# Will this change to a Trainium2 kernel pass its check?

The kernel runs 3 model parts in a row (fastc, vitl, phimoe) on the 8 cores of one Trainium2 chip. It is written with Tile and Bass and kept as a source tree under src/, which a build step joins into one file. The check builds it, runs it in the instruction-level simulator with the race detector on, and compares the outputs with a reference. The source before the change passes.

## The change

~~~diff
--- a/src/common/exchange.py
+++ b/src/common/exchange.py
@@ -1,5 +1,6 @@
 from contextlib import contextmanager
 from concourse import mybir
+from src.common.engines import whole
 from src.common.names import EVERYONE
 class Opened:
     def __init__(self, cc):
@@ -13,11 +14,12 @@
 def opened(m, outs, sends, stream=None):
     with m.tc.collective(replica_groups=EVERYONE, shared_outs=outs, sems=sends, stream=stream) as cc:
         yield Opened(cc)
-def everyone(m, moves, stream=None):
-    with opened(m, [out for out, *_ in moves], len(moves), stream) as cc:
+def aside(m, behind, *moves):
+    with opened(m, [out for out, *_ in moves], len(moves), "aside") as cc:
+        m.nc.gpsimd.keepalive_nop([m.nc.gpsimd.lower_ap(whole(t)) for t in behind])
         cc.send(*moves)
 def in_written_order(m):
-    return m.tc.manual_schedule(engines={mybir.EngineType.Pool})
+    return m.tc.manual_schedule(engines={mybir.EngineType.Pool, mybir.EngineType.SP})
 def to_all(out, src, pattern, **sizes):
     return out, src, "repeat", pattern, sizes or None
 def swap(out, src, pattern, **sizes):
--- a/src/fastc/attend.py
+++ b/src/fastc/attend.py
@@ -1,6 +1,6 @@
 from src.common.attention import Attention
 from src.common.engines import section
-from src.common.exchange import everyone, swap
+from src.common.exchange import swap
 from src.common.warm import keep_warm
 from src.fastc.config import GROUPS, HALO, OWN, ROWS, WINDOW
 from src.fastc.plan import ORDER, ROW_TILES
@@ -40,6 +40,6 @@
         done.act = [f.qT, f.rinv, m.const.half, *f.PT, *m.arena.pairs[2:]]
         done.dve = [f.part, f.top, f.rinv, f.mix_send, m.arena.pairs[0], m.arena.pairs[1], m.arena.pairs[3]]
         done.pool = [f.kT, f.rest, *f.PT]
-def to_owners(m, f):
-    everyone(m, [swap(f.mix_got[:, :, :].rearrange("p g (r c) -> p g r c", c=64), f.mix_send[:, :, :, :], "R p S g c -> S p g R c")])
+def to_owners(f):
+    return swap(f.mix_got[:, :, :].rearrange("p g (r c) -> p g r c", c=64), f.mix_send[:, :, :, :], "R p S g c -> S p g R c")
 
--- a/src/fastc/final.py
+++ b/src/fastc/final.py
@@ -1,5 +1,5 @@
 from src.common.engines import section
-from src.common.exchange import everyone, to_all
+from src.common.exchange import to_all
 from src.common.names import ALU
 from src.common.norms import normalize
 from src.fastc.config import EPS, GROUPS, HALO, OWN, ROWS
@@ -28,9 +28,9 @@
         done.act = [f.hT, m.arena.pairs[3]]
         done.dve = [f.x, f.y0, s.stats, s.mv, s.rstd, s.xn, f.hT, *f.bc.values(), v.bias, v.bv2, v.cols.cols, m.arena.pairs[1], m.arena.pairs[3]]
         done.pool = [s.rstd, s.mv, m.const.half]
-def to_next(m, f, v):
-    everyone(m, [to_all(v.c_all[:, :, :].rearrange("p k (r t) -> p k r t", t=OWN), f.hT[:, :, HALO : HALO + OWN], "R p k t -> S p k R t")])
-def to_rows(m, f, y0_all):
+def to_next(f, v):
+    return to_all(v.c_all[:, :, :].rearrange("p k (r t) -> p k r t", t=OWN), f.hT[:, :, HALO : HALO + OWN], "R p k t -> S p k R t")
+def to_rows(f, y0_all):
     rows = y0_all[:, :].rearrange("(r g p) f -> g r p f", g=2, p=80)
-    everyone(m, [to_all(rows[0], f.y0[HALO:ROWS, 0, :], "R p f -> S R p f"), to_all(rows[1], f.y0[0:80, 1, :], "R p f -> S R p f")], stream="rows")
+    return to_all(rows[0], f.y0[HALO:ROWS, 0, :], "R p f -> S R p f"), to_all(rows[1], f.y0[0:80, 1, :], "R p f -> S R p f")
 
--- a/src/fastc/qkv.py
+++ b/src/fastc/qkv.py
@@ -1,5 +1,5 @@
 from src.common.engines import Banks, section
-from src.common.exchange import in_written_order, opened, swap
+from src.common.exchange import swap
 from src.common.names import ACT, ALU
 from src.common.norms import normalize, turn
 from src.fastc.config import EPS, HALO, OWN, WINDOW
@@ -68,14 +68,10 @@
         act.did(nc.scalar.activation(out=f.rinv[:, 1:2], in_=m.const.half[0:84, 0:1], func=ACT.Exp))
         done.pe = [m.const.ones, f.rows, f.hT, f.wv, m.arena.pairs[2]]
         done.act = [f.va, f.vb, f.rinv, m.const.half, m.arena.pairs[2]]
-def to_heads(m, f):
-    with in_written_order(m):
-        with opened(m, [f.qT[0:64, :], f.kT[0:64, :]], 2) as cc:
-            queries_keys(m, f)
-            cc.send(swap(f.qT[0:64, HALO : HALO + 1280].rearrange("p (r t) -> p r t", t=OWN), f.qk[0:64, :, :], "R p S t -> S p R t"),
-                    swap(f.kT[0:64, :].rearrange("p (r t) -> p r t", t=OWN), f.qk[64:128, :, :], "R p S t -> S p R t"))
-        with opened(m, [f.V[:, :, 0:64]], 2, stream="values") as cc:
-            values(m, f)
-            cc.send(swap(f.V[:, 0:8, 0:64], f.va[:, :, :], "R p S c -> S p R c"),
-                    swap(f.V[:, 8:10, 0:64], f.vb[:, :, :], "R (j p) S c -> S (R p) j c", p=16))
+def to_heads(f):
+    return (swap(f.qT[0:64, HALO : HALO + 1280].rearrange("p (r t) -> p r t", t=OWN), f.qk[0:64, :, :], "R p S t -> S p R t"),
+            swap(f.kT[0:64, :].rearrange("p (r t) -> p r t", t=OWN), f.qk[64:128, :, :], "R p S t -> S p R t"))
+def values_to_heads(f):
+    return (swap(f.V[:, 0:8, 0:64], f.va[:, :, :], "R p S c -> S p R c"),
+            swap(f.V[:, 8:10, 0:64], f.vb[:, :, :], "R (j p) S c -> S (R p) j c", p=16))
 
--- a/src/phimoe/leave.py
+++ b/src/phimoe/leave.py
@@ -1,10 +1,9 @@
 from src.common.engines import section
-from src.common.exchange import everyone, to_all
+from src.common.exchange import to_all
 from src.common.names import ALU
 from src.phimoe.config import OWN, ROWS
 def leave(m, h):
     nc, pe, dve = m.nc, m.pe, m.dve
-    everyone(m, [to_all(h.mix_all[:, :, :], h.mix[:, :], "R p f -> S p R f")])
     with section(m, "ph_leave") as done:
         by_half = h.mix_all[:, :, :].rearrange("p (v a) (h b) -> p a v h b", a=2, b=OWN)
         for a in range(2):
@@ -19,5 +18,8 @@
         dve.did(nc.vector.tensor_tensor(h.y2[:, :], ps, xr, ALU.add))
         done.pe = [h.mixT, h.wo, m.arena.pairs[0]]
         done.dve = [h.mix_all, h.mixT, h.x_all, h.y2, m.arena.pairs[0]]
-    everyone(m, [to_all(h.y2_all[:, :].rearrange("p (r f) -> p r f", f=256), h.y2[:, :], "R p f -> S p R f")])
+def mix_to_all(h):
+    return to_all(h.mix_all[:, :, :], h.mix[:, :], "R p f -> S p R f")
+def y2_to_all(h):
+    return to_all(h.y2_all[:, :].rearrange("p (r f) -> p r f", f=256), h.y2[:, :], "R p f -> S p R f")
 
--- a/src/phimoe/qkv.py
+++ b/src/phimoe/qkv.py
@@ -1,10 +1,11 @@
-from src.common.exchange import everyone, to_all
+from src.common.exchange import to_all
 from src.common.names import ALU
 from src.common.norms import normalize
 from src.phimoe.config import EPS, OWN, ROWS
-def enter(m, v, h, y1_all):
-    everyone(m, [to_all(h.x_all[:, :, :], v.y1[96:128, :], "R p f -> S p R f")])
-    everyone(m, [to_all(y1_all[:, :].rearrange("(r p) f -> r p f", p=128), v.y1[:, :], "R p f -> S R p f")], stream="rows")
+def last_rows(v, h):
+    return to_all(h.x_all[:, :, :], v.y1[96:128, :], "R p f -> S p R f")
+def to_rows(v, y1_all):
+    return to_all(y1_all[:, :].rearrange("(r p) f -> r p f", p=128), v.y1[:, :], "R p f -> S R p f")
 def qkv(m, h):
     nc, pe, act, dve, s = m.nc, m.pe, m.act, m.dve, h.norm
     half = m.pid_dve & 1
--- a/src/schedule.py
+++ b/src/schedule.py
@@ -1,57 +1,79 @@
+from src.common.exchange import aside, in_written_order, opened
 from src.common.names import BF16
 from src.common.stream import Stream
 from src.fastc import attend as fc_attend
 from src.fastc.conv import conv
 from src.fastc.ffn import ffn
 from src.fastc.final import final, to_next, to_rows
-from src.fastc.qkv import to_heads
+from src.fastc.qkv import queries_keys, to_heads, values, values_to_heads
 from src.fastc.start import Meanwhile, load_small, start
 from src.fastc.state import Fastc
 from src.phimoe import attend as ph_attend
-from src.phimoe.leave import leave
+from src.phimoe.leave import leave, mix_to_all, y2_to_all
 from src.phimoe.prepare import prepare
-from src.phimoe.qkv import enter as ph_enter
+from src.phimoe.qkv import last_rows
+from src.phimoe.qkv import to_rows as y1_to_rows
 from src.phimoe.state import Phimoe
 from src.vitl import attend as vl_attend
 from src.vitl.enter import enter
 from src.vitl.fold import Fold
 from src.vitl.mlp import mlp, project
 from src.vitl.state import Vitl
+def fastc(m, f, v, h, stream):
+    start(m, f, stream)
+    with opened(m, [f.qT[0:64, :], f.kT[0:64, :]], 2) as cc:
+        ffn(m, f, f.xin, "f1", f.f1up, f.f1down, Meanwhile(m, f), (0, 3))
+        queries_keys(m, f)
+        cc.send(*to_heads(f))
+    with opened(m, [f.V[:, :, 0:64]], 2, "values") as cc:
+        values(m, f)
+        cc.send(*values_to_heads(f))
+    stream.start(4, 5, 6, behind=(f.kT, f.V))
+    with opened(m, [f.mix_got[:, :, :]], 1) as cc:
+        fc_attend.attend(m, f)
+        cc.send(fc_attend.to_owners(f))
+    load_small(m, f, v, h)
+    stream.start(7, 8, 9, behind=(f.mix_got,))
+    with opened(m, [v.c_all[:, :, :]], 1) as cc:
+        conv(m, f)
+        stream.start(10, 11)
+        ffn(m, f, f.x, "f2", f.f2up, f.f2down, Fold(m, v), (0, 9))
+        final(m, f, v)
+        cc.send(to_next(f, v))
+def vitl(m, f, v, h, stream, y0_all):
+    prepare(m, v, h)
+    stream.start(12, 13, behind=(v.c_all,))
+    aside(m, (v.c_all,), *to_rows(f, y0_all))
+    with opened(m, [v.mix_got[:, :, :]], 1) as cc:
+        enter(m, v)
+        stream.start(14)
+        v.load_late(m, y0_all)
+        vl_attend.attend(m, v)
+        cc.send(vl_attend.to_owners(v))
+    m.nc.sync.dma_start(out=m.outs[0][:, :], in_=y0_all[:, :])
+    project(m, v)
+    with opened(m, [h.x_all[:, :, :]], 1) as cc:
+        stream.start(15)
+        mlp(m, v, h.norm)
+        cc.send(last_rows(v, h))
+    stream.start(16, 17)
+def phimoe(m, v, h, y1_all):
+    aside(m, (h.x_all,), y1_to_rows(v, y1_all))
+    m.nc.sync.dma_start(out=m.outs[1][:, :], in_=y1_all[:, :])
+    with opened(m, [h.mix_all[:, :, :]], 1) as cc:
+        ph_attend.attend(m, h)
+        cc.send(mix_to_all(h))
+    with opened(m, [h.y2_all[:, :]], 1) as cc:
+        leave(m, h)
+        cc.send(y2_to_all(h))
+    m.nc.sync.dma_start(out=m.outs[2][:, :], in_=h.y2_all[:, :])
 def run(m):
-    nc, outs = m.nc, m.outs
-    y0_all = nc.dram_tensor("y0_all", [1280, 512], BF16)
-    y1_all = nc.dram_tensor("y1_all", [1024, 1024], BF16)
+    y0_all = m.nc.dram_tensor("y0_all", [1280, 512], BF16)
+    y1_all = m.nc.dram_tensor("y1_all", [1024, 1024], BF16)
     stream = Stream(m)
     f, v, h = Fastc(m, stream), Vitl(m, stream), Phimoe(m, stream)
-    start(m, f, stream)
-    ffn(m, f, f.xin, "f1", f.f1up, f.f1down, Meanwhile(m, f), (0, 3))
-    to_heads(m, f)
-    stream.start(4, 5, 6, behind=(f.kT, f.V))
-    fc_attend.attend(m, f)
-    fc_attend.to_owners(m, f)
-    load_small(m, f, v, h)
-    stream.start(7, 8, 9, behind=(f.mix_got,))
-    conv(m, f)
-    stream.start(10, 11)
-    ffn(m, f, f.x, "f2", f.f2up, f.f2down, Fold(m, v), (0, 9))
-    final(m, f, v)
-    to_next(m, f, v)
-    prepare(m, v, h)
-    stream.start(12, 13, behind=(v.c_all,))
-    to_rows(m, f, y0_all)
-    enter(m, v)
-    stream.start(14)
-    v.load_late(m, y0_all)
-    nc.sync.dma_start(out=outs[0][:, :], in_=y0_all[:, :])
-    vl_attend.attend(m, v)
-    vl_attend.to_owners(m, v)
-    project(m, v)
-    stream.start(15)
-    mlp(m, v, h.norm)
-    stream.start(16, 17)
-    ph_enter(m, v, h, y1_all)
-    nc.sync.dma_start(out=outs[1][:, :], in_=y1_all[:, :])
-    ph_attend.attend(m, h)
-    leave(m, h)
-    nc.sync.dma_start(out=outs[2][:, :], in_=h.y2_all[:, :])
+    with in_written_order(m):
+        fastc(m, f, v, h, stream)
+        vitl(m, f, v, h, stream, y0_all)
+        phimoe(m, v, h, y1_all)
 
--- a/src/vitl/attend.py
+++ b/src/vitl/attend.py
@@ -1,6 +1,6 @@
 from src.common.attention import Attention
 from src.common.engines import section
-from src.common.exchange import everyone, swap
+from src.common.exchange import swap
 from src.common.names import ACT
 from src.vitl.plan import ORDER
 def items(m, v):
@@ -28,6 +28,6 @@
         done.pe = [v.qT, v.kT, v.V, v.top, m.const.minus, *v.PT, *m.arena.pairs]
         done.act = [v.qT, v.rinv, m.const.half, *v.PT, *m.arena.pairs[2:]]
         done.dve = [v.top, v.rinv, v.mix_send, m.arena.pairs[0], m.arena.pairs[1], m.arena.pairs[3]]
-def to_owners(m, v):
-    everyone(m, [swap(v.mix_got[:, :, :], v.mix_send[:, :, :, :].rearrange("p s h c -> p s (h c)"), "R p S f -> S p R f")])
+def to_owners(v):
+    return swap(v.mix_got[:, :, :], v.mix_send[:, :, :, :].rearrange("p s h c -> p s (h c)"), "R p S f -> S p R f")
 
~~~

## Review

The diff puts Pool and SP in written order over the whole run and opens exchanges before the compute that feeds them. Which lines of src/ issue work on gpsimd or sync, start stream parts, or open collectives, and in which files do they stand?

~~~text
$ grep -rnE 'gpsimd|nc\.sync|\.start\(|collective|manual_schedule|keepalive|everyone\(|pid_|EngineType' src
src/vitl/mlp.py:35:        pool.did(nc.gpsimd.tensor_scalar(v.cols.cols[:, b : b + 32], v.cols.cols[:, b : b + 32], SLOPE, None, ALU.mult))
src/vitl/mlp.py:37:        pool.did(nc.gpsimd.tensor_tensor(v.xb[:, :], v.x[:, 0, :], v.b_down[:, :], ALU.add))
src/vitl/state.py:44:        self.cols.load(m, done, m.nc.sync)
src/vitl/state.py:46:        m.nc.sync.dma_start(out=self.bv[:, :], in_=m.ins["vitl_b_v"].unsqueeze(0)).then_inc(in_bv, 16)
src/vitl/state.py:49:        q, i, in_b, in_xr = m.nc.sync, m.ins, m.tc.alloc_semaphore("in_vl_b"), m.tc.alloc_semaphore("in_xr")
src/vitl/fold.py:16:        g = nc.gpsimd
src/vitl/attend.py:32:    everyone(m, [swap(v.mix_got[:, :, :], v.mix_send[:, :, :, :].rearrange("p s h c -> p s (h c)"), "R p S f -> S p R f")])
src/schedule.py:29:    stream.start(4, 5, 6, behind=(f.kT, f.V))
src/schedule.py:33:    stream.start(7, 8, 9, behind=(f.mix_got,))
src/schedule.py:35:    stream.start(10, 11)
src/schedule.py:40:    stream.start(12, 13, behind=(v.c_all,))
src/schedule.py:43:    stream.start(14)
src/schedule.py:45:    nc.sync.dma_start(out=outs[0][:, :], in_=y0_all[:, :])
src/schedule.py:49:    stream.start(15)
src/schedule.py:51:    stream.start(16, 17)
src/schedule.py:53:    nc.sync.dma_start(out=outs[1][:, :], in_=y1_all[:, :])
src/schedule.py:56:    nc.sync.dma_start(out=outs[2][:, :], in_=h.y2_all[:, :])
src/common/stream.py:8:        m.nc.sync.keepalive_nop([m.nc.sync.lower_ap(whole(t)) for t in tensors])
src/common/stream.py:30:                    self.m.nc.sync.dma_start(out=out, in_=src).then_inc(sem, 16)
src/common/machine.py:14:        self.pid, self.pid_dve = self.nc.sync.partition_id(), self.nc.vector.partition_id()
src/common/machine.py:16:            Line(self.tc.alloc_semaphore("did_" + n), e) for n, e in (("pe", self.nc.tensor), ("act", self.nc.scalar), ("dve", self.nc.vector), ("pool", self.nc.gpsimd)))
src/common/consts.py:10:        g, pool = m.nc.gpsimd, m.pool
src/common/exchange.py:14:    with m.tc.collective(replica_groups=EVERYONE, shared_outs=outs, sems=sends, stream=stream) as cc:
src/common/exchange.py:16:def everyone(m, moves, stream=None):
src/common/exchange.py:20:    return m.tc.manual_schedule(engines={mybir.EngineType.Pool})
src/common/norms.py:14:        return m.pool.did(m.nc.gpsimd.memset(self.mv[:, :, :], 1.0))
src/common/norms.py:29:        root.append(pool.did(nc.gpsimd.tensor_tensor(s.rstd[:, g : g + 1], s.mv[:, g, 1:2], m.const.half[:, 0:1], ALU.pow)))
src/phimoe/state.py:48:        q, i = m.nc.sync, m.ins
src/phimoe/leave.py:7:    everyone(m, [to_all(h.mix_all[:, :, :], h.mix[:, :], "R p f -> S p R f")])
src/phimoe/leave.py:18:        xr = h.x_all[:, 7, m.ds((m.pid_dve & 3) * 256, 256)]
src/phimoe/leave.py:22:    everyone(m, [to_all(h.y2_all[:, :].rearrange("p (r f) -> p r f", f=256), h.y2[:, :], "R p f -> S p R f")])
src/phimoe/prepare.py:9:    pool.did(nc.gpsimd.tensor_copy(out=h.ident32[:, :], in_=c.ident[:, :]))
src/phimoe/qkv.py:6:    everyone(m, [to_all(h.x_all[:, :, :], v.y1[96:128, :], "R p f -> S p R f")])
src/phimoe/qkv.py:7:    everyone(m, [to_all(y1_all[:, :].rearrange("(r p) f -> r p f", p=128), v.y1[:, :], "R p f -> S R p f")], stream="rows")
src/phimoe/qkv.py:10:    half = m.pid_dve & 1
src/fastc/start.py:9:    q, pid = nc.sync, m.pid
src/fastc/start.py:20:    q, i = m.nc.sync, m.ins
src/fastc/start.py:34:        in_out, q = m.tc.alloc_semaphore("in_out_rows"), m.nc.sync
src/fastc/start.py:47:        g = nc.gpsimd
src/fastc/final.py:32:    everyone(m, [to_all(v.c_all[:, :, :].rearrange("p k (r t) -> p k r t", t=OWN), f.hT[:, :, HALO : HALO + OWN], "R p k t -> S p k R t")])
(46 lines in all)
~~~

The printed lines named gpsimd, sync, start and collective sites but the list was cut at 40 of 46 lines. The diff opens h.x_all before mlp and h.mix_all before attend; src/phimoe/state.py is among the files shown. Where are x_all, mix_all, mix and y2_all placed in memory, and which tiles does phimoe load through sync?

~~~text
$ cat -n src/phimoe/state.py | sed -n '1,75p'
1	from src.common.columns import Columns
2	from src.common.names import BF16, F32
3	from src.common.norms import NormScratch
4	from src.common.stream import RING, RING_AT, SLOT
5	from src.phimoe.config import COLS, IDENT32, MASK, MIX_ALL, MIX_ORD, NORM, OWN, ROWS, SMALL, X_ALL, Y2, Y2_ALL
6	class Phimoe:
7	    def __init__(self, m, stream):
8	        at, i = m.arena.at, m.ins
9	        self.cols = Columns(m, "ph", [(k, i["phimoe_" + k]) for k in ("g_a", "b_a")], COLS, spare=2)
10	        self.ident32 = at("ident32", [128, 128], F32, IDENT32)
11	        self.mask = at("ph_mask", [64, OWN], F32, MASK)
12	        self.tiles16 = at("ph_tiles16", [OWN, 4, OWN], BF16, MASK + 64)
13	        self.rot = at("ph_rot", [128, 128], BF16, MASK + 192)
14	        fixed = RING_AT + RING * SLOT
15	        self.keys, self.values = (at("ph_" + n, [128, OWN, 2, 128], BF16, fixed + b) for n, b in (("keys", 0), ("values", 8192)))
16	        self.x_all = at("ph_x_all", [ROWS, 8, 1024], BF16, X_ALL)
17	        self.norm = NormScratch(m, "ph_n", ROWS, 1, 1024, NORM)
18	        self.next, self.m_at = SMALL, at
19	        place = self.small
20	        self.xT = place("ph_xT", [128, 8, OWN], BF16)
21	        self.scaled = place("ph_scaled", [128, 2, 8, OWN], F32)
22	        self.hT = place("ph_hT", [128, 2, 8, OWN], BF16)
23	        self.raw = place("ph_raw", [128, 5, OWN], BF16)
24	        self.qk = place("ph_qk", [128, 5, OWN], BF16)
25	        self.v_new = place("ph_v_new", [OWN, 128], BF16)
26	        self.sT = place("ph_sT", [128, 2, 64], F32)
27	        self.s_new = place("ph_s_new", [64, OWN], F32)
28	        self.P = place("ph_P", [64, 272], F32)
29	        self.Pn = place("ph_Pn", [64, 272], BF16)
30	        self.PT = place("ph_PT", [128, 2, 64], BF16)
31	        self.PT_new = place("ph_PT_new", [OWN, 64], BF16)
32	        self.stats = place("ph_stats", [64, 8], F32)
33	        self.mix = place("ph_mix", [128, 64], BF16)
34	        assert self.next <= X_ALL
35	        self.mix_all = at("ph_mix_all", [128, 8, 64], BF16, MIX_ALL)
36	        self.mixT = at("ph_mixT", [128, 16, ROWS], BF16, MIX_ORD)
37	        self.y2 = at("ph_y2", [ROWS, 256], BF16, Y2)
38	        self.y2_all = at("ph_y2_all", [ROWS, 2048], BF16, Y2_ALL)
39	        self.wq = stream.add("ph_wq", 16, 0, i["phimoe_w_q"])
40	        self.wk, self.wv, self.wo = (stream.add("ph_w" + c, 17, b, i["phimoe_w_" + c]) for c, b in (("k", 0), ("v", 4096), ("o", 8192)))
41	    def small(self, name, shape, dtype):
42	        size = 4 if dtype == F32 else 2
43	        for n in shape[1:]:
44	            size *= n
45	        self.next, at = self.next + (size + 31) // 32 * 32, self.next
46	        return self.m_at(name, shape, dtype, at)
47	    def load(self, m, done):
48	        q, i = m.nc.sync, m.ins
49	        for t, k in ((self.keys, "phimoe_k_past"), (self.values, "phimoe_v_past")):
50	            sem = m.tc.alloc_semaphore("in_" + k)
51	            for b in range(0, OWN, 8):
52	                q.dma_start(out=t[:, b : b + 8, :, :], in_=i[k][b : b + 8, 0, :, :].rearrange("b (t p) e -> p b t e", p=128)).then_inc(sem, 16)
53	            done.more[(sem, 32)] = [t]
54	        r = self.cols.n - 2
55	        self.cols.load(m, done, q, [(self.cols.rows[r + j : r + j + 1, c : c + 64], i[k]) for j, k in enumerate(("phimoe_cos", "phimoe_sin")) for c in (0, 64)])
~~~

Lines 16, 33, 35 and 38 place x_all at X_ALL, ROWS partitions by 16384 bytes, mix_all at MIX_ALL, mix inside the small area from SMALL, y2_all at Y2_ALL. The numbers come from a config import. Which numbers do the constants of the three models have, and which fixed places overlap X_ALL?

~~~text
$ grep -rnE '^ *[A-Z][A-Z0-9_, ]* = |at\("|\bat\(|small\(|place\("' src
src/main.py:3:EIGHT, HEADS = ("core_a", "core_b", "hbm"), ("core_a", "core_b")
src/vitl/config.py:1:TOKENS, WIDTH, HIDDEN, HEADS = 1024, 1024, 4096, 16
src/vitl/config.py:2:FIRST = 256
src/vitl/config.py:3:OWN = 128
src/vitl/config.py:4:EPS = 1e-5
src/vitl/config.py:5:SLOPE = 1.702
src/vitl/config.py:6:COLS, SMALL = 208896, 209920
src/vitl/config.py:7:PT, Y1, V, MIX_SEND, MIX_GOT, MIXT, XR, B_O, X1, QT, KT, C_ALL = (
src/vitl/config.py:9:HID = 2048
src/vitl/config.py:10:XB, B_DOWN, NORM, HT = 31744, 35840, 37888, 40064 + 32
src/vitl/state.py:13:        self.ba16 = at("vl_ba16", [128, 8], BF16, SMALL)
src/vitl/state.py:14:        self.bias = at("vl_bias", [128, 2], F32, SMALL + 32)
src/vitl/state.py:15:        self.bv = at("vl_bv", [1, 128], BF16, SMALL + 64)
src/vitl/state.py:16:        self.bv2 = at("vl_bv2", [1, 128], BF16, SMALL + 320)
src/vitl/state.py:17:        self.top = at("vl_top", [128, 16], BF16, COLS + 608)
src/vitl/state.py:18:        self.rinv = at("vl_rinv", [128, 4], F32, COLS + 640)
src/vitl/state.py:19:        self.c_all = at("vl_c_all", [128, 4, 1280], BF16, C_ALL)
src/vitl/state.py:20:        self.qT = at("vl_qT", [128, 2, 1024], BF16, QT)
src/vitl/state.py:21:        self.kT = at("vl_kT", [128, 2, 1024], BF16, KT)
src/vitl/state.py:22:        self.V = at("vl_V", [128, 8, 2, 66], BF16, V)
src/vitl/state.py:23:        self.PT = [at(f"vl_PT{j}", [128, 8, 256], BF16, PT + 4096 * j) for j in range(2)]
src/vitl/state.py:24:        self.mix_send = at("vl_mix_send", [128, 8, 2, 64], BF16, MIX_SEND)
src/vitl/state.py:25:        self.mix_got = at("vl_mix_got", [128, 8, 128], BF16, MIX_GOT)
src/vitl/state.py:26:        self.mixT = at("vl_mixT", [128, 8, 128], BF16, MIXT)
src/vitl/state.py:27:        self.xr = at("vl_xr", [128, 512], BF16, XR)
src/vitl/state.py:28:        self.b_o = at("vl_b_o", [1, 1024], BF16, B_O)
src/vitl/state.py:29:        self.b_down = at("vl_b_down", [128, 1024], BF16, B_DOWN)
src/vitl/state.py:30:        self.x = at("vl_x", [128, 1, 1024], F32, X1)
src/vitl/state.py:31:        self.xb = at("vl_xb", [128, 1024], F32, XB)
src/vitl/state.py:33:        self.hT = at("vl_hT", [128, 8, 128], BF16, HT)
src/vitl/state.py:34:        self.hid = at("vl_hid", [128, 32, 128], BF16, HID)
src/vitl/state.py:35:        self.y1 = at("vl_y1", [128, 1024], BF16, Y1)
src/vitl/state.py:37:        self.low = at("vl_low", [128, 384], F32, RING_AT + 6 * SLOT + 9216)
src/vitl/plan.py:1:ORDER = "mmm r" + "e e m e r e" + "e v m e v m e r e" * 6 + "e v e v e e" + "v v"
src/schedule.py:32:    load_small(m, f, v, h)
src/common/arena.py:2:SLAB_BYTES = 212_000
src/common/arena.py:3:BANK = 512
src/common/arena.py:10:    def at(self, name, shape, dtype, offset):
src/common/stream.py:3:SLOT = 16384
src/common/stream.py:4:RING = 8
(144 lines in all)
~~~

Those lines gave SLOT 16384, RING 8, XB 31744, B_DOWN 35840, NORM 37888, HT 40096 and HID 2048 for vitl, but the cut hid phimoe's numbers. Which lines of src/ carry numbers of four or more digits at the head or in an assignment, so that X_ALL, MIX_ALL, Y2_ALL, RING_AT and the continuation of vitl's line 7 appear?

~~~text
$ grep -rnE '^[A-Z][A-Z0-9_, ]+ = .*([0-9]{4}|_|[+])|^ +[0-9]{4,}|^    [0-9]+, [0-9]+|^ +[A-Z0-9_]+( [+] [0-9]+)?, [A-Z0-9_]+' src
src/main.py:3:EIGHT, HEADS = ("core_a", "core_b", "hbm"), ("core_a", "core_b")
src/vitl/config.py:1:TOKENS, WIDTH, HIDDEN, HEADS = 1024, 1024, 4096, 16
src/vitl/config.py:6:COLS, SMALL = 208896, 209920
src/vitl/config.py:8:    2048, 10240, 13952, 18432, 20480, 22528, 24576, 25600, 27648, 43008, 47104, 51200)
src/vitl/config.py:9:HID = 2048
src/vitl/config.py:10:XB, B_DOWN, NORM, HT = 31744, 35840, 37888, 40064 + 32
src/vitl/state.py:7:                             V, X1, XB, XR, Y1)
src/vitl/plan.py:1:ORDER = "mmm r" + "e e m e r e" + "e v m e v m e r e" * 6 + "e v e v e e" + "v v"
src/common/arena.py:2:SLAB_BYTES = 212_000
src/common/stream.py:3:SLOT = 16384
src/common/stream.py:5:RING_AT = 61440
src/phimoe/config.py:1:ROWS, WIDTH = 32, 2048
src/phimoe/config.py:4:SCALE = 0.088388348
src/phimoe/config.py:5:COLS, IDENT32, MASK = 210496, 210944, 211456
src/phimoe/config.py:6:SMALL, X_ALL = 12288, 18432
src/phimoe/config.py:7:MIX_ALL, MIX_ORD, Y2, Y2_ALL, NORM = 34816, 35840, 36864, 43008, 47104
src/build.py:13:SRC = Path(__file__).resolve().parent
src/build.py:14:NAME = (SRC / "NAME").read_text().strip()
src/fastc/config.py:1:TOKENS, WIDTH, HIDDEN, HEADS = 1280, 512, 2048, 8
src/fastc/config.py:7:COLS, BROW, BCAST, X, MIX, NORM, HT, DIAG, TRIG, MASK, S = 2048, 4096, 6144, 9856, 13952, 18048, 20224, 21568, 30784, 32704, 32768
src/fastc/state.py:5:KEYS_EARLY = ["g_f1", "b_f1", "b_f1up"]
src/fastc/state.py:6:KEYS = ["g_a", "b_a", "g_c", "b_c", "b_pw1", "g_dw", "b_dw", "g_f2", "b_f2", "b_f2up"]
src/fastc/state.py:7:ROW_KEYS = ["b_f1down", "b_v", "b_o", "b_pw1", "b_pw2", "b_f2down"]
~~~

X_ALL is 18432, so x_all covers 18432 to 34816; vitl's x at 27648 with 4096 bytes lies inside, and xb at 31744 with 4096 bytes overlaps it up to 34816. The diff opens x_all before mlp. Where in src/vitl/mlp.py are x, xb and other tiles in that range last used and released, and does Pool work stand there?

~~~text
$ cat -n src/vitl/mlp.py | sed -n '1,78p'
1	from src.common.engines import Banks, section
2	from src.common.names import ACT, ALU
3	from src.common.norms import normalize, turn
4	from src.common.warm import keep_warm
5	from src.vitl.config import EPS, SLOPE
6	def turn_mix(m, v):
7	    nc, ticks = m.nc, []
8	    for i, line in enumerate((m.act, m.dve)):
9	        ps = m.arena.bank16(6 + i)[:, 0:512]
10	        for j in range(4):
11	            t = nc.tensor.transpose(ps[:, 128 * j : 128 * j + 128], v.mix_got[:, 4 * i + j, :], m.const.ident[:, :])
12	        line.wait(m.pe.did(t))
13	        out = v.mixT[:, 4 * i : 4 * i + 4, :].rearrange("p k t -> p (k t)")
14	        ticks.append(line.did(nc.scalar.copy(out=out, in_=ps) if line is m.act else nc.vector.tensor_copy(out=out, in_=ps)))
15	    return ticks
16	def add_mix(m, v):
17	    nc, pe, dve = m.nc, m.pe, m.dve
18	    mixT, ready = turn_mix(m, v), []
19	    for c in range(2):
20	        ps, cols = m.arena.bank(4 + c), slice(512 * c, 512 * c + 512)
21	        nc.tensor.matmul(ps, lhsT=m.const.ones[0:1, 0:128], rhs=v.b_o[:, cols], start=True, stop=False)
22	        for k in range(8):
23	            pe.wait(mixT[k // 4])
24	            last = nc.tensor.matmul(ps, lhsT=v.mixT[:, k, :], rhs=v.wo[:, k, cols], start=False, stop=k == 7)
25	        dve.wait(pe.did(last))
26	        ready.append(dve.did(nc.vector.tensor_tensor(v.x[:, 0, cols], ps, v.xr[:, :], ALU.add)))
27	    return ready
28	def project(m, v):
29	    nc, pool, s = m.nc, m.pool, v.norm
30	    with section(m, "vl_project") as done:
31	        keep_warm(m, 12)
32	        ready = add_mix(m, v)
33	        xn = normalize(m, v.x, s, EPS, [ready])
34	        b = v.cols.at["b_up"]
35	        pool.did(nc.gpsimd.tensor_scalar(v.cols.cols[:, b : b + 32], v.cols.cols[:, b : b + 32], SLOPE, None, ALU.mult))
36	        pool.wait(ready[1])
37	        pool.did(nc.gpsimd.tensor_tensor(v.xb[:, :], v.x[:, 0, :], v.b_down[:, :], ALU.add))
38	        turn(m, s, v.hT, (6, 7), xn, lambda k: v.cols("g_m", k), lambda k: v.cols("b_m", k), warm=(9,))
39	        done.pe = [v.mix_got, m.const.ident, m.const.ones, v.b_o, v.mixT, v.wo, s.xn, m.arena.pairs[0], m.arena.pairs[2], m.arena.pairs[3]]
40	        done.act = [v.mixT, v.hT, v.cols.cols, m.arena.pairs[3]]
41	        done.dve = [v.mixT, v.hT, v.cols.cols, v.x, v.xr, s.stats, s.mv, s.rstd, s.xn, m.arena.pairs[2], m.arena.pairs[3]]
42	        done.pool = [s.rstd, s.mv, m.const.half, v.cols.cols, v.x, v.xb, v.b_down]
43	def mlp(m, v, next_norm):
44	    nc, pe, act, dve = m.nc, m.pe, m.act, m.dve
45	    with section(m, "vl_mlp") as done:
46	        next_norm.clear(m)
47	        banks, hid = Banks(m, (0, 1, 2, 3)), []
48	        for t in range(32):
49	            b = banks.take()
50	            ps = m.arena.bank(b)[:, 0:128]
51	            for k in range(8):
52	                last = nc.tensor.matmul(ps, lhsT=v.up[t // 8][:, k, t % 8 * 128 : t % 8 * 128 + 128], rhs=v.hT[:, k, :], start=k == 0, stop=k == 7)
53	            act.wait(pe.did(last))
54	            if t % 8 == 7 and t < 24:
55	                done.more[pe.now()] = [v.up[t // 8]]
56	            hid.append(act.did(nc.scalar.activation(out=v.hid[:, t, :], in_=ps, func=ACT.Silu, scale=SLOPE, bias=v.cols("b_up", t))))
57	            banks.give(b, hid[t])
58	        for t in range(32):
59	            pe.wait(hid[t])
60	            for c in range(2):
61	                last = nc.tensor.matmul(m.arena.bank(4 + c), lhsT=v.hid[:, t, :], rhs=v.down[t // 8][:, t % 8, 512 * c : 512 * c + 512], start=t == 0, stop=t == 31)
62	        act.did(nc.scalar.activation(out=v.rinv[:, 0:1], in_=m.const.half[:, 0:1], func=ACT.Exp))
63	        dve.wait(pe.did(last))
64	        for c in range(2):
65	            cols = slice(512 * c, 512 * c + 512)
66	            dve.did(nc.vector.scalar_tensor_tensor(v.y1[:, cols], m.arena.bank(4 + c), 1 / SLOPE, v.xb[:, cols], ALU.mult, ALU.add))
67	        done.pe = [v.up[3], *v.down, v.hT, v.hid, *m.arena.pairs[0:3]]
68	        done.act = [v.hid, v.rinv, m.const.half, v.cols.cols, m.arena.pairs[0], m.arena.pairs[1]]
69	        done.dve = [v.y1, v.xb, m.arena.pairs[2]]
70	        done.pool = [next_norm.mv]
~~~

Line 66 reads xb on DVE in the section vl_mlp and line 69 releases it there; the diff opens x_all before that section, and xb from 31744 to 35840 meets x_all from 18432 to 34816. Line 46 clears next_norm, and line 70 lists Pool. Where does lib define collective, its claim of shared_outs and manual_schedule?

~~~text
$ grep -rnE 'def collective|shared_outs|def manual_schedule|def prepare_collective|class Collective|class .*Collective|def keepalive_nop' lib/concourse
(library or docs, not printed)
~~~

The grep pointed to lib/concourse/tile.py line 603 for the context class, 692 for its shared_outs and tile_rust.pyi lines 667 and 695 for manual_schedule and collective_wait_slots. What do lines 603 to 682 say about when the opening claims the declared outputs and when peers are told to write?

~~~text
$ cat -n lib/concourse/tile.py | sed -n '603,682p'
(library or docs, not printed)
~~~

tile.py lines 603 to 682 showed that the ready signal is issued on Pool; they did not show the claim of memory. x_all and xb come from arena.at. What do src/common/arena.py, engines.py and exchange.py say of how tiles are placed, released in sections and claimed at opening?

~~~text
$ grep -rnE '^(class|def|from|import|@| +def| +self\.| +with| +yield| +return| +for| +if| +[a-z_.]+[(=]| +[a-z, ]+ = ).*(slab|tile|alloc|SLAB|critical|release|acquire|reads|writes|done|whole|wait_inc|signal|ready|add_dep|pool|sync)' src/common
src/common/arena.py:8:        self.slab = nc.alloc_sbuf_tensor("slab", [128, SLAB_BYTES // 4], F32)
src/common/arena.py:9:        self.pairs = [nc.alloc_psum_tensor(f"banks{2 * i}{2 * i + 1}", [128, 2, BANK], F32) for i in range(4)]
src/common/arena.py:15:        return self.nc.alloc_sbuf_tensor_at(name, shape, dtype, offset=self.base + offset)
src/common/engines.py:21:        self.pe, self.act, self.dve, self.pool, self.more = [], [], [], [], {}
src/common/engines.py:24:    lines = {"pe": m.pe, "act": m.act, "dve": m.dve, "pool": m.pool}
src/common/engines.py:28:    with m.tc.tile_critical(name=name, done=table):
src/common/engines.py:29:        yield done
src/common/engines.py:31:            tensors = getattr(done, key)
src/common/engines.py:35:        for key, tensors in done.more.items():
src/common/engines.py:37:def whole(t):
src/common/stream.py:1:from src.common.engines import section, whole
src/common/stream.py:8:        m.nc.sync.keepalive_nop([m.nc.sync.lower_ap(whole(t)) for t in tensors])
src/common/stream.py:21:        with section(self.m, "load") as done:
src/common/stream.py:23:            self.emit(done, *slots)
src/common/stream.py:24:            next(iter(done.more.values())).extend(behind)
src/common/stream.py:25:    def emit(self, done, *slots):
src/common/stream.py:28:                sem = self.m.tc.alloc_semaphore("in_" + name)
src/common/stream.py:30:                    self.m.nc.sync.dma_start(out=out, in_=src).then_inc(sem, 16)
src/common/machine.py:14:        self.pid, self.pid_dve = self.nc.sync.partition_id(), self.nc.vector.partition_id()
src/common/machine.py:15:        self.pe, self.act, self.dve, self.pool = (
src/common/consts.py:10:        g, pool = m.nc.gpsimd, m.pool
src/common/consts.py:11:        pool.wait(pool.did(g.memset(self.ident[:, :], 0.0)))
src/common/consts.py:12:        first = pool.did(g.affine_select(out=self.ident[:, :], in_=self.ident[:, :], compare_op=ALU.not_equal, fill=1.0, base=0,
src/common/consts.py:17:        return first, pool.did(g.tensor_scalar(self.minus[:, :], self.ident[:, :], -1.0, None, ALU.mult))
src/common/columns.py:13:    def load(self, m, done, queue, more=()):
src/common/columns.py:15:        sem = m.tc.alloc_semaphore("in_" + self.name)
src/common/attention.py:14:    def max(self, q, pieces, width, part, tile, end):
src/common/attention.py:26:        self.top[tile] = t
src/common/attention.py:31:        for a, (tile, top) in enumerate(tops):
src/common/attention.py:32:            pe.wait(self.top[tile])
src/common/exchange.py:11:            self.cc.wait_inc(sem, inc, acquire=[out])
src/common/norms.py:14:        return m.pool.did(m.nc.gpsimd.memset(self.mv[:, :, :], 1.0))
src/common/norms.py:15:def normalize(m, x, s, eps, ready=(None, None)):
src/common/norms.py:16:    nc, dve, pool = m.nc, m.dve, m.pool
src/common/norms.py:21:            dve.wait(ready[g][c] if isinstance(ready[g], list) else ready[g])
src/common/norms.py:29:        root.append(pool.did(nc.gpsimd.tensor_tensor(s.rstd[:, g : g + 1], s.mv[:, g, 1:2], m.const.half[:, 0:1], ALU.pow)))
~~~

arena.py line 15 places tiles at fixed offsets in SBUF and engines.py line 28 wraps a section in tile_critical; exchange.py line 11 names each output in the acquire= of its wait_inc. The printed lines did not show where the opening claims x_all. Which lines of lib/concourse/tile.py issue the ready signal, and upon which memory?

~~~text
$ grep -rnE 'ready|def __enter__|acquire_for_writing=|overlap|signal_dests|def collective\b' lib/concourse/tile.py
(library or docs, not printed)
~~~

The grep pointed in lib/concourse/tile.py to the comment at line 2422 on the ready signal, but did not show its memory. Do lines 2400 to 2479 show upon what memory the signal waits and what later users of overlapping bytes, such as xb, get from it?

~~~text
$ cat -n lib/concourse/tile.py | sed -n '2400,2479p'
(library or docs, not printed)
~~~

Lines 2400 to 2479 of lib/concourse/tile.py gather the declared inputs and outputs together and take the slots and token before the signal loop; they did not show its memory accesses. Do the next lines, 2480 to 2555, give the signal those tensors as operands, and does anything refuse later work on their bytes?

~~~text
$ cat -n lib/concourse/tile.py | sed -n '2480,2555p'
(library or docs, not printed)
~~~

Lines 2482 to 2487 of lib/concourse/tile.py answer that, for groups that are not HBM pairs, the declared outputs, here x_all, are operands of the first signal's release; no line there refuses later use of them. Open remains whether SP in written order blocks for ever. What does src/common/stream.py start wait for on SP, and with which section does it load part 15 ahead of mlp?

~~~text
$ cat -n src/common/stream.py | sed -n '1,40p'
1	from src.common.engines import section, whole
2	from src.common.names import BF16
3	SLOT = 16384
4	RING = 8
5	RING_AT = 61440
6	def hold(m, tensors):
7	    if tensors:
8	        m.nc.sync.keepalive_nop([m.nc.sync.lower_ap(whole(t)) for t in tensors])
9	class Stream:
10	    def __init__(self, m):
11	        self.m, self.loads = m, {}
12	    def add(self, name, slot, inner, src):
13	        t = self.place(name, slot, inner, src.shape[0] // 128, src.shape[1])
14	        self.load(name, slot, t, [(t[:, :, :], src.rearrange("(k p) n -> p k n", p=128))])
15	        return t
16	    def place(self, name, slot, inner, k, n):
17	        return self.m.arena.at(name, [128, k, n], BF16, RING_AT + (slot % RING) * SLOT + inner)
18	    def load(self, name, slot, tensor, moves):
19	        self.loads.setdefault(slot, []).append((name, tensor, moves))
20	    def start(self, *slots, behind=()):
21	        with section(self.m, "load") as done:
22	            hold(self.m, behind)
23	            self.emit(done, *slots)
24	            next(iter(done.more.values())).extend(behind)
25	    def emit(self, done, *slots):
26	        for s in slots:
27	            for name, tensor, moves in self.loads.pop(s):
28	                sem = self.m.tc.alloc_semaphore("in_" + name)
29	                for out, src in moves:
30	                    self.m.nc.sync.dma_start(out=out, in_=src).then_inc(sem, 16)
31	                done.more[(sem, 16 * len(moves))] = [tensor]
~~~

stream.py lines 20 to 31 show that start issues its DMAs on SP inside a tile_critical section, after a keepalive on the tensors passed as behind, where there are any; they did not show which reader of the old ring slot it waits for, so the SP cycle stays open. On the lines read, the overlap of x_all and xb weighs most. Does the check on the changed kernel report it?

## Verdict

1. The change opens the collective for h.x_all before stream.start(15) and mlp; formerly everyone opened it in ph_enter, after mlp.
2. phimoe/state.py:16 and phimoe/config.py:6 put x_all at 18432, 8*1024*2 = 16384 bytes on 32 partitions, so it ends at 34816. vitl/state.py:31 and vitl/config.py:10 put xb at 31744, 1024*4 = 4096 bytes, ending at 35840. Bytes 31744 to 34816 are shared.
3. mlp.py:66 reads xb on DVE at the end of vl_mlp, and line 69 lists it there. xb is still live while x_all is open.
4. Before: the ready signal, traced after mlp, carried x_all as release (tile.py:2482-2487), so it likely followed the xb read by overlap of bytes.
5. Now: the signal is traced before mlp and is likely ordered behind earlier accesses, such as project's, but not behind mlp's. A peer that finishes its own mlp may send y1 rows into x_all while a slower core has yet to read xb. Nothing read orders that remote write behind the read.
6. The signal's release likely looks only backwards, so no cycle is seen at this opening. The SP order in stream.py:20-31 and the other early openings (qT, V, c_all, mix_got, mix_all, y2_all) were not fully closed and stay open.
7. The xb race weighs most: likely data race.

Forecast: data race.

## The check

~~~text
tile_stack_fastc_vitl_phimoe.py: 35 modules, 1361 lines
E   concourse.bass_interp.WorkerRaceCondition: Worker process crashed during simulation: 1 (exit code 1), 3 (exit code 1), 4 (exit code 1), 6 (exit code 1), 8 (exit code 1)
E   Worker 1 raised bass_rust.RaceCondition: Multi-core race on timed_kernel/ph_x_all_209: prior op issued by core 0, current op issued by core 6 (detected on core 0)
E   WRITE(timed_kernel/ph_x_all_209) without proper synchronization with prior op READ(timed_kernel/vl_xb_181) which is core 0 DVE instruction #266, but this WRITE is only synchronized with core 0 DVE instructions through #265.
E   Prior Instruction I-3152 : DVE TensorScalarPtr wait:S[DMAHOSTGEN1_88]>=64 out=[dt.bfloat16@timed_kernel/vl_y1_188_set:[[1024, 128], [1, 512]]] in=[dt.float32@banks45_set:[[1024, 128], [1, 512]], 0.5875440658049353, dt.float32@timed_kernel/vl_xb_181_set:[[1024, 128], [1, 512]]] op0=AluOpType.mult reverse0=False op1=AluOpType.add reverse1=False apply_transpose=False is_tensor_scalar_addr=False is_scalar_tensor_tensor=True is_tensor_tensor_scan=False negate_second_output=False  update:S[did_dve]++1 layer=timed_kernel
E   Current Instruction I-3161 :  PL RemoteDMABroadcastHostgenTriggerAnt wait:S[monotonic_255]>=R[Pool_monotonic_255_cnt] out=[dt.bfloat16@timed_kernel/ph_x_all_209_set:[[8192, 32], [1, 8192]]] in=[dt.bfloat16@timed_kernel/vl_y1_188_set+98304:[[1024, 32], [1, 1024]]] contiguous_bytes=2048 remote_sem=124 remote_sem_name=collective_1_88 local_sem_update=SyncUpdate(sync_type='semaphore', id=156, ant_name='DMAHOSTGEN0_88', update_mode='sem-add-imm', update_value=16, update_reg=None) src_stride_d=0 src_stride_i=262144 src_stride_j=0 dst_stride_s=2048 dst_stride_i=262144 dst_stride_j=0 dim_i=32 dim_j=1 dst_shared=False cce=0 cce_dtype=0 replica_group_size=8 port_peer_only=False  layer=timed_kernel
E   Prior READ AP: PhysicalAccessPattern(ap=[[1024, 128], [1, 512]], offset=0, dtype=dt.float32, dynamic_ap_info=None, memref='timed_kernel/vl_xb_181', memsetref='timed_kernel/vl_xb_181_set', shape_register=None, bass_ap=None)
E   Current WRITE AP: PhysicalAccessPattern(ap=[[8192, 32], [1, 1024]], offset=6144, dtype=dt.bfloat16, dynamic_ap_info=None, memref='timed_kernel/ph_x_all_209', memsetref='timed_kernel/ph_x_all_209_set', shape_register=None, bass_ap=None)
E   Shadow view of prior READ:1790
E   Shadow view of current WRITE:1794
E   Prior Instruction Traceback:
E     File "test_sim_stack_fastc_vitl_phimoe.py", line 1161, in test_tile_stack_fastc_vitl_phimoe
E       _rtest()
E     File "test_sim_stack_fastc_vitl_phimoe.py", line 867, in test_tile_stack_fastc_vitl_phimoe
E       _ret = tile_stack_fastc_vitl_phimoe_kernel(tc, ins, outs)
E     File "src/main.py:12, in tile_stack_fastc_vitl_phimoe_kernel
E       schedule__run(common_machine__Machine(tc, ins, outs))
E     File "src/schedule.py:77, in schedule__run
E       schedule__vitl(m, f, v, h, stream, y0_all)
E     File "src/schedule.py:57, in schedule__vitl
E       vitl_mlp__mlp(m, v, h.norm)
E     File "src/vitl/mlp.py:66, in vitl_mlp__mlp
E       dve.did(nc.vector.scalar_tensor_tensor(v.y1[:, cols], m.arena.bank(4 + c), 1 / vitl_config__SLOPE, v.xb[:, cols], common_names__ALU.mult, common_names__ALU.add))
E   Current Instruction Traceback:
E     File "test_sim_stack_fastc_vitl_phimoe.py", line 1161, in test_tile_stack_fastc_vitl_phimoe
E       _rtest()
E     File "test_sim_stack_fastc_vitl_phimoe.py", line 867, in test_tile_stack_fastc_vitl_phimoe
E       _ret = tile_stack_fastc_vitl_phimoe_kernel(tc, ins, outs)
E     File "src/main.py:12, in tile_stack_fastc_vitl_phimoe_kernel
E       schedule__run(common_machine__Machine(tc, ins, outs))
E     File "src/schedule.py:77, in schedule__run
E       schedule__vitl(m, f, v, h, stream, y0_all)
E     File "src/schedule.py:58, in schedule__vitl
E       cc.send(phimoe_qkv__last_rows(v, h))
E     File "src/common/exchange.py:11, in send
E       inc = self.cc.remote_dma_broadcast_einops(out, src, remote_sem=sem, sizes=sizes, **{kind: pattern})
E     File "concourse/tile.py", line 989, in remote_dma_broadcast_einops
E     File "concourse/bass.py", line 830, in remote_dma_broadcast_einops
E   (The other workers' errors are in this exception's `raised`, and on stderr.)
1 failed
~~~

## Finding the cause

The run names core 0 DVE reading vl_xb at mlp.py:66 and core 6 writing ph_x_all. A cure that keeps the early opening is to place xb elsewhere; QT at 43008 with 4096 bytes ends at NORM 47104 of phimoe. Which lines of src/ use xb, XB, QT, qT and y2_all?

~~~text
$ grep -rnE '\bxb\b|\bXB\b|\bQT\b|v\.qT|y2_all|Y2_ALL|h\.norm|next_norm|NORM\b' src
src/vitl/config.py:7:PT, Y1, V, MIX_SEND, MIX_GOT, MIXT, XR, B_O, X1, QT, KT, C_ALL = (
src/vitl/config.py:10:XB, B_DOWN, NORM, HT = 31744, 35840, 37888, 40064 + 32
src/vitl/mlp.py:37:        pool.did(nc.gpsimd.tensor_tensor(v.xb[:, :], v.x[:, 0, :], v.b_down[:, :], ALU.add))
src/vitl/mlp.py:42:        done.pool = [s.rstd, s.mv, m.const.half, v.cols.cols, v.x, v.xb, v.b_down]
src/vitl/mlp.py:43:def mlp(m, v, next_norm):
src/vitl/mlp.py:46:        next_norm.clear(m)
src/vitl/mlp.py:66:            dve.did(nc.vector.scalar_tensor_tensor(v.y1[:, cols], m.arena.bank(4 + c), 1 / SLOPE, v.xb[:, cols], ALU.mult, ALU.add))
src/vitl/mlp.py:69:        done.dve = [v.y1, v.xb, m.arena.pairs[2]]
src/vitl/mlp.py:70:        done.pool = [next_norm.mv]
src/vitl/state.py:6:from src.vitl.config import (B_DOWN, B_O, C_ALL, COLS, HID, HT, KT, MIX_GOT, MIX_SEND, MIXT, NORM, OWN, PT, QT, SMALL,
src/vitl/state.py:7:                             V, X1, XB, XR, Y1)
src/vitl/state.py:20:        self.qT = at("vl_qT", [128, 2, 1024], BF16, QT)
src/vitl/state.py:31:        self.xb = at("vl_xb", [128, 1024], F32, XB)
src/vitl/state.py:32:        self.norm = NormScratch(m, "vl_n", 128, 1, 1024, NORM)
src/vitl/fold.py:17:        pool.did(g.memset(v.qT[:, :, :], 0.0))
src/vitl/fold.py:25:        done.pool += [v.qT, v.kT, v.V, self.m.const.ones, self.m.const.ident]
src/vitl/enter.py:11:            for j, out in enumerate((v.qT, v.kT)):
src/vitl/enter.py:36:        done.dve = [v.qT, v.V, v.bias, m.arena.pairs[0], m.arena.pairs[3]]
src/vitl/attend.py:11:        maxes.append((v.qT[:, h, c : c + 128], keys, 1024, v.top[:, i : i + 1], i, None))
src/vitl/attend.py:14:        q = v.qT[:, h, c : c + 256]
src/vitl/attend.py:15:        rows.append(([(i, v.top[:, i : i + 1]) for i in (2 * w, 2 * w + 1)], v.qT[64:65, h, c : c + 256]))
src/vitl/attend.py:28:        done.pe = [v.qT, v.kT, v.V, v.top, m.const.minus, *v.PT, *m.arena.pairs]
src/vitl/attend.py:29:        done.act = [v.qT, v.rinv, m.const.half, *v.PT, *m.arena.pairs[2:]]
src/schedule.py:57:        mlp(m, v, h.norm)
src/schedule.py:66:    with opened(m, [h.y2_all[:, :]], 1) as cc:
src/schedule.py:69:    m.nc.sync.dma_start(out=m.outs[2][:, :], in_=h.y2_all[:, :])
src/phimoe/config.py:7:MIX_ALL, MIX_ORD, Y2, Y2_ALL, NORM = 34816, 35840, 36864, 43008, 47104
src/phimoe/state.py:5:from src.phimoe.config import COLS, IDENT32, MASK, MIX_ALL, MIX_ORD, NORM, OWN, ROWS, SMALL, X_ALL, Y2, Y2_ALL
src/phimoe/state.py:17:        self.norm = NormScratch(m, "ph_n", ROWS, 1, 1024, NORM)
src/phimoe/state.py:38:        self.y2_all = at("ph_y2_all", [ROWS, 2048], BF16, Y2_ALL)
src/phimoe/leave.py:24:    return to_all(h.y2_all[:, :].rearrange("p (r f) -> p r f", f=256), h.y2[:, :], "R p f -> S p R f")
src/phimoe/attend.py:55:    s = h.norm
src/phimoe/qkv.py:10:    nc, pe, act, dve, s = m.nc, m.pe, m.act, m.dve, h.norm
src/fastc/config.py:7:COLS, BROW, BCAST, X, MIX, NORM, HT, DIAG, TRIG, MASK, S = 2048, 4096, 6144, 9856, 13952, 18048, 20224, 21568, 30784, 32704, 32768
src/fastc/state.py:4:from src.fastc.config import BCAST, BROW, COLS, DIAG, GROUPS, HALO, HT, MASK, MIX, NORM, OWN, ROWS, S, TAPS, TRIG, WINDOW, X
src/fastc/state.py:19:        self.norm = NormScratch(m, "fc_n", ROWS, GROUPS, 512, NORM)
~~~

Line 31 of src/vitl/state.py places xb from XB. A new place must not meet a tile that lives from project through mlp. Which vitl tiles and loads, with the lines hidden so far, are placed from 41000 to 47104, and where does load_late write b_down and xr?

~~~text
$ cat -n src/vitl/state.py | sed -n '1,62p'
1	from src.common.columns import Columns
2	from src.common.engines import section
3	from src.common.names import BF16, F32
4	from src.common.norms import NormScratch
5	from src.common.stream import RING_AT, SLOT
6	from src.vitl.config import (B_DOWN, B_O, C_ALL, COLS, HID, HT, KT, MIX_GOT, MIX_SEND, MIXT, NORM, OWN, PT, QT, SMALL,
7	                             V, X1, XB, XR, Y1)
8	class Vitl:
9	    def __init__(self, m, stream):
10	        at, i = m.arena.at, m.ins
11	        keys = ["g_a", "b_a", "g_m", "b_m", "b_up", "b_q", "b_k"]
12	        self.cols = Columns(m, "vl", [(k, i["vitl_" + k]) for k in keys], COLS)
13	        self.ba16 = at("vl_ba16", [128, 8], BF16, SMALL)
14	        self.bias = at("vl_bias", [128, 2], F32, SMALL + 32)
15	        self.bv = at("vl_bv", [1, 128], BF16, SMALL + 64)
16	        self.bv2 = at("vl_bv2", [1, 128], BF16, SMALL + 320)
17	        self.top = at("vl_top", [128, 16], BF16, COLS + 608)
18	        self.rinv = at("vl_rinv", [128, 4], F32, COLS + 640)
19	        self.c_all = at("vl_c_all", [128, 4, 1280], BF16, C_ALL)
20	        self.qT = at("vl_qT", [128, 2, 1024], BF16, QT)
21	        self.kT = at("vl_kT", [128, 2, 1024], BF16, KT)
22	        self.V = at("vl_V", [128, 8, 2, 66], BF16, V)
23	        self.PT = [at(f"vl_PT{j}", [128, 8, 256], BF16, PT + 4096 * j) for j in range(2)]
24	        self.mix_send = at("vl_mix_send", [128, 8, 2, 64], BF16, MIX_SEND)
25	        self.mix_got = at("vl_mix_got", [128, 8, 128], BF16, MIX_GOT)
26	        self.mixT = at("vl_mixT", [128, 8, 128], BF16, MIXT)
27	        self.xr = at("vl_xr", [128, 512], BF16, XR)
28	        self.b_o = at("vl_b_o", [1, 1024], BF16, B_O)
29	        self.b_down = at("vl_b_down", [128, 1024], BF16, B_DOWN)
30	        self.x = at("vl_x", [128, 1, 1024], F32, X1)
31	        self.xb = at("vl_xb", [128, 1024], F32, XB)
32	        self.norm = NormScratch(m, "vl_n", 128, 1, 1024, NORM)
33	        self.hT = at("vl_hT", [128, 8, 128], BF16, HT)
34	        self.hid = at("vl_hid", [128, 32, 128], BF16, HID)
35	        self.y1 = at("vl_y1", [128, 1024], BF16, Y1)
36	        self.raw, self.folded = (stream.place(n, 6, b, k, 384) for n, b, k in (("vl_raw", 0, 8), ("vl_folded", 6144, 4)))
37	        self.low = at("vl_low", [128, 384], F32, RING_AT + 6 * SLOT + 9216)
38	        stream.load("vl_raw", 6, self.raw, [(self.raw[:, :, 128 * j : 128 * j + 128], i["vitl_w_" + k].rearrange("(k p) n -> p k n", p=128))
39	                                            for j, k in enumerate("qkv")])
40	        self.wo = stream.add("vl_wo", 7, 0, i["vitl_w_o"])
41	        self.up = [stream.add(f"vl_up{j}", 8 + j, 0, i["vitl_w_up"][:, j * 1024 : (j + 1) * 1024]) for j in range(4)]
42	        self.down = [stream.add(f"vl_down{j}", 12 + j, 0, i["vitl_w_down"][j * 1024 : (j + 1) * 1024, :]) for j in range(4)]
43	    def load(self, m, done):
44	        self.cols.load(m, done, m.nc.sync)
45	        in_bv = m.tc.alloc_semaphore("in_vl_bv")
46	        m.nc.sync.dma_start(out=self.bv[:, :], in_=m.ins["vitl_b_v"].unsqueeze(0)).then_inc(in_bv, 16)
47	        done.more[(in_bv, 16)] = [self.bv]
48	    def load_late(self, m, y0_all):
49	        q, i, in_b, in_xr = m.nc.sync, m.ins, m.tc.alloc_semaphore("in_vl_b"), m.tc.alloc_semaphore("in_xr")
50	        with section(m, "vl_load_late") as done:
51	            self.load_late_in(q, i, in_b, in_xr, done, m, y0_all)
52	    def load_late_in(self, q, i, in_b, in_xr, done, m, y0_all):
53	        q.dma_start(out=self.b_o[:, :], in_=i["vitl_b_o"].unsqueeze(0)).then_inc(in_b, 16)
54	        q.dma_start(out=self.b_down[:, :], in_=i["vitl_b_down"].unsqueeze(0).to_broadcast([128, 1024])).then_inc(in_b, 16)
55	        q.dma_start(out=self.xr[:, :], in_=y0_all[m.ds(m.pid * OWN + 256, OWN), :]).then_inc(in_xr, 16)
56	        done.more.update({(in_b, 32): [self.b_o, self.b_down], (in_xr, 16): [self.xr, y0_all]})
~~~

The grep showed that xb has its write at mlp.py:37 and its read at line 66, and that qT's readers stand in src/vitl/attend.py; the read of state.py showed load_late filling b_down at 35840 and xr at 24576. qT and later y2_all are both placed on bytes 43008 to 47104. Does the check pass with xb placed there?

The message names vl_xb, read by core 0 on DVE at src/vitl/mlp.py:66, and ph_x_all, written by core 6 through cc.send at src/schedule.py:58. X_ALL 18432 plus 8*1024*2 is 34816; XB 31744 plus 1024*4 is 35840, so 31744 to 34816 is shared on 32 partitions. The change opens h.x_all ahead of mlp in schedule.py, so core 0's ready signal precedes its DVE read of xb, and core 6 may send once its own mlp is done. The parent opened x_all after mlp. qT's 4096 bytes at QT 43008 are last used in vl_attend, before project writes xb; y2_all at 43008 is opened after mlp. NORM of phimoe begins at 47104, where the moved xb ends.

~~~diff
--- a/src/vitl/config.py
+++ b/src/vitl/config.py
@@ -7,5 +7,5 @@
 PT, Y1, V, MIX_SEND, MIX_GOT, MIXT, XR, B_O, X1, QT, KT, C_ALL = (
     2048, 10240, 13952, 18432, 20480, 22528, 24576, 25600, 27648, 43008, 47104, 51200)
 HID = 2048
-XB, B_DOWN, NORM, HT = 31744, 35840, 37888, 40064 + 32
+XB, B_DOWN, NORM, HT = 43008, 35840, 37888, 40064 + 32
 
~~~

The race between vl_xb and ph_x_all should go away, since x_all now ends at 34816 and xb starts at 43008, while x_all stays open ahead of mlp. The check likely passes; a further race at another early opening, such as mix_all or y2_all, is less likely.

~~~text
tile_stack_fastc_vitl_phimoe.py: 35 modules, 1361 lines
Relative error of output 0 in the simulator: 4.113e-03
Relative error of output 1 in the simulator: 4.798e-03
Relative error of output 2 in the simulator: 5.650e-03
1 passed
~~~

## Why

In src/schedule.py the change opens the collective for h.x_all before mlp; the earlier source opened it in ph_enter, after mlp. On 32 partitions x_all covers bytes 18432 to 34816 and vitl's xb covered 31744 to 35840, so the two shared 31744 to 34816. The run raised RaceCondition: core 6's write into ph_x_all, sent at src/schedule.py:58, was not ordered behind core 0's DVE read of vl_xb at src/vitl/mlp.py:66. With XB moved to 43008 in src/vitl/config.py as the one further edit, and x_all still opened before mlp, the check passed. In these runs shared bytes held where x_all was opened after mlp and failed where it was opened before mlp's read of xb, and the early opening held once xb lay outside x_all.

Read before the verdict: src/phimoe/state.py:1-75, src/vitl/mlp.py:1-78, lib/concourse/tile.py:603-682, lib/concourse/tile.py:2400-2479, lib/concourse/tile.py:2480-2555, src/common/stream.py:1-40.
